# Will this change to a Trainium2 kernel pass its check?

The kernel runs 3 model parts in a row (ditxl, bertb, codegen350) on the 8 cores of one Trainium2 chip. It is written with Tile and Bass and kept as a source tree under src/, which a build step joins into one file. The check builds it, runs it in the instruction-level simulator with the race detector on, and compares the outputs with a reference. The source before the change passes.

## The change

~~~diff
--- a/src/codegen350/ff.py
+++ b/src/codegen350/ff.py
@@ -2,27 +2,32 @@
 from src.common.kernel import ACT
 from src.codegen350 import config as c
 HID, SHARE, SUM = 3, (4, 5), 6
-def up(k):
-    t, s, pe, act = k.t, k.s, k.pe, k.act
+def up(k, first, last_chunk):
+    t, s, pe = k.t, k.s, k.pe
     ps = k.bank(HID)[:, : 4 * c.B].rearrange("p (m b) -> p m b", m=4)
-    for m in range(4):
+    if first == 0:
+        pe.wait_ge(s.late_f, 32)
+    for m in range(first, last_chunk):
         for j in range(c.KC):
             last = pe.matmul(ps[:, m, :], t.c_wup[:, j, 128 * m : 128 * m + 128], t.c_hT[:, j, :], start=j == 0, stop=j == c.KC - 1)
-    last.then_inc(s.cf_pe, 1)
-    act.wait_ge(s.cf_pe, 1)
+    if last_chunk == 4:
+        last.then_inc(s.cf_pe, 1)
 def gelu(k):
     t, s = k.t, k.s
     ps = k.bank(HID)[:, : 4 * c.B].rearrange("p (m b) -> p m b", m=4)
+    k.act.wait_ge(s.cf_pe, 1)
     for m in range(4):
         k.act.activation(t.c_hid[:, m, :], ps[:, m, :], ACT.Gelu_apprx_tanh, bias=t.b_cols[:, 62 + m : 63 + m]).then_inc(s.cf_act, 1)
-def share(k):
-    t, s, pe, act, dve = k.t, k.s, k.pe, k.act, k.dve
+def share_start(k):
+    t, s, pe = k.t, k.s, k.pe
     pe.wait_ge(s.cl_dve, 13)
     for a in range(2):
         o, at = k.bank(SHARE[a])[: c.B, :], slice(512 * a, 512 * a + 512)
         pe.matmul(o, t.c_fr[:], t.c_bdn[:, at], start=True, stop=False, skip_group_check=True)
         for i in range(4):
             pe.matmul(o[:, 128 * i : 128 * i + 128], t.c_xm[:, (4 * a + i) % c.XC, :], t.ident[:], start=False, stop=False, skip_group_check=True)
+def share(k):
+    t, s, pe, act, dve = k.t, k.s, k.pe, k.act, k.dve
     for a in range(2):
         o, at = k.bank(SHARE[a])[: c.B, :], slice(512 * a, 512 * a + 512)
         for m in range(4):
--- a/src/codegen350/load.py
+++ b/src/codegen350/load.py
@@ -9,7 +9,7 @@
     return tile[:], src.rearrange("b h (p two) e -> (h p) b (two e)", two=2)
 def keys(k, i):
     issue(k, c.KEYS[i], [piece(k, "k_past", i, (k.t.c_k0, k.t.c_k1, k.t.c_k2, k.t.c_k3)[i])])
-COUNTS = {"late_f": 32, "late_v": 96}
+COUNTS = {"late_v": 96}
 def qkv(k):
     for i, n in enumerate("qkv"):
         k.sp.dma_start(k.t.c_wqkv[:, i], k.ins["codegen350_w_" + n].rearrange("(k p) n -> p k n", p=128)).then_inc(k.s.late_q, 16)
--- a/src/plan.py
+++ b/src/plan.py
@@ -41,10 +41,10 @@
 assert received_end <= EARLY_AT + 2 * 6912 and k0_end <= MIDDLE_AT and weights_end <= k0_at and over_wo_end <= ff_at and k1_end <= ff_at + 10368
 assert c_acts_end <= k2_at and acts_end <= FIRST_AT, (c_acts_end - k2_at, acts_end - FIRST_AT)
 assert FREE >= 0, FREE
-LOADED = {"late_f": {"c_wup", "c_wdn"}, "late_v": {"c_v0", "c_v1", "c_v2", "c_v3", "c_wo"}}
-LATE = LOADED["late_f"] | LOADED["late_v"]
-NEW = {"c_nmax", "c_mrow", "c_ps", "c_dd", "c_u", "c_mix", "c_hid", "c_part", "b_out"}
+LOADED = {"late_v": {"c_v0", "c_v1", "c_v2", "c_v3", "c_wo"}}
+LATE = LOADED["late_v"]
+NEW = {"c_nmax", "c_mrow", "c_ps", "c_dd", "c_u", "c_mix", "c_part", "b_out"}
 SUM = {"c_part", "c_pr", "c_blk", "c_y", "ident"}
 FIRST = {n for n, *_ in PLAN} - LATE - NEW - SUM | {"ident"}
-SECOND = NEW | LATE | {"c_sb", "c_nm", "c_p", "c_xm", "c_z", "c_v", "c_hT", "c_hrow", "c_fr", "c_bdn", "ones", "ident", "b_cols", "b_y"}
+SECOND = NEW | LATE | {"c_sb", "c_nm", "c_p", "c_xm", "c_z", "c_v", "c_hid", "c_wdn", "c_hrow", "c_fr", "c_bdn", "ones", "ident", "b_y"}
 
--- a/src/schedule.py
+++ b/src/schedule.py
@@ -85,21 +85,27 @@
     k.pe.wait_ge(k.s.bd_act, 5)
     k.pe.wait_ge(k.s.ro_act, 1)
     keys.turns(k, 6, (6, 7, 0))
+    k.pe.wait_ge(k.s.ro_act, 2)
+    keys.turns(k, 9, (4,))
+    k.pe.wait_ge(k.s.cr_dve, rot.COLUMNS)
+    keys.turns(k, 10, (5,))
     keys.turned(k, k.pe, 9)
+    keys.turns(k, 11, (6,))
+    keys.turned(k, k.pe, 12)
     down.residual(k, 1)
 def codegen350(k):
     cqkv.ln_start(k)
     down.down(k, 1, 7, 9)
     cqkv.ln_end(k)
-    k.pe.wait_ge(k.s.cl_act, 2)
+    k.pe.wait_ge(k.s.cr_dve, rot.ROT)
     k.pe.wait_ge(k.s.dn_dve, 18)
-    keys.turns(k, 9, (6, 7, 3))
-    k.pe.wait_ge(k.s.cr_dve, rot.ROT)
-    k.pe.wait_ge(k.s.ro_act, 2)
     cqkv.products(k)
-    keys.turned(k, k.pe, 12)
+    k.act.preload_act_table(ACT.Gelu_apprx_tanh)
+    cff.up(k, 0, 2)
+    scores.scores(k)
+    cff.up(k, 2, 4), cff.gelu(k)
+    k.act.preload_act_table_set("natural_log_exp_and_others")
     k.pe.wait_ge(k.s.cq_dve, 4)
-    scores.scores(k)
     for p in range(3):
         down.total(k, 1, p)
     out.rows(k, 1)
@@ -107,11 +113,10 @@
     scores.maximum(k)
     k.pe.wait_ge(k.s.ro_act, 4)
     bout.rows(k)
-    cff.up(k)
     scores.exps(k)
+    cff.share_start(k)
     k.pe.wait_ge(k.s.br_act, 1)
     scores.values(k)
-    cff.gelu(k)
     cff.share(k)
 def program(k):
     tc, nc, s, t = k.tc, k.nc, k.s, k.t
~~~

## Review

The change moves codegen350's up product, gelu and key turns, drops the late_f load count and reassigns c_hid, c_wdn and c_wup in the plan sets. What order of calls do lines 1 to 80 of src/schedule.py set?

~~~text
$ cat -n src/schedule.py | sed -n '1,80p'
1	from concourse import mybir
2	from src.bertb import ff, qkv as bqkv
3	from src.bertb import heads as bheads
4	from src.bertb import oproj as boproj
5	from src.bertb import out as bout
6	from src.codegen350 import ff as cff
7	from src.codegen350 import keys, rot, scores
8	from src.codegen350 import qkv as cqkv
9	from src import stream_order as stream
10	from src.codegen350.load import COUNTS
11	from src.plan import FIRST, LOADED, SECOND, SUM
12	from src.common import exchange, setup
13	from src.common.warm import warm
14	from src.ditxl import columns, down, heads, ln1, load, mod, oproj, out, own, qkv, up
15	BF, ACT = mybir.dt.bfloat16, mybir.ActivationFunctionType
16	def first_vectors(k):
17	    mod.silu(k)
18	    load.short_rows(k)
19	    columns.first_biases(k, 6)
20	    mod.first(k, 7)
21	    load.late_rows(k)
22	def start(k):
23	    k.act.preload_act_table_set("exp_and_others")
24	    setup.constants(k)
25	    load.early(k)
26	    qkv.fixed(k)
27	    mod.cond(k, 7)
28	    k.act.preload_act_table_set("natural_log_exp_and_others")
29	    ln1.ln1(k, lambda: first_vectors(k), lambda: mod.first_total(k, 7))
30	    mod.apply_first(k)
31	def ditxl(k):
32	    heads.run(k)
33	    oproj.send_mix(k)
34	    mod.second_total(k, 4)
35	    own.own_rows(k, 4)
36	    bqkv.columns(k, 4)
37	    oproj.project(k, 0), oproj.ln2_start(k, 0), oproj.ln2_end(k, 0), oproj.send_h2(k, 0)
38	    oproj.project(k, 1)
39	    up.up(k, 0)
40	    oproj.ln2_start(k, 1)
41	    up.up(k, 1)
42	    oproj.ln2_end(k, 1), oproj.send_h2(k, 1)
43	    k.act.preload_act_table(ACT.Gelu_apprx_tanh)
44	    up.up(k, 2)
45	    bqkv.fixed(k)
46	    down.residual(k, 0)
47	    down.down(k, 0, 0, 6)
48	    down.down(k, 0, 6, 9)
49	    down.total(k, 0, 0), bqkv.hand_over(k, 0)
50	    down.total(k, 0, 1), bqkv.hand_over(k, 1)
51	    for m in range(3):
52	        up.late(k, m, m + 1), up.gelu(k, 1, m, m + 1)
53	    k.act.preload_act_table_set("natural_log_exp_and_others")
54	def bertb(k):
55	    bqkv.products(k), bqkv.empty(k)
56	    bheads.run(k, lambda: (down.total(k, 0, 2), boproj.residual(k)))
57	    boproj.send_mix(k, 8)
58	    up.late(k, 3, 1)
59	    k.pe.wait_ge(k.s.at_mix, 8)
60	    keys.turns(k, 0, (0, 4, 5))
61	    keys.turned(k, k.pe, 3)
62	    boproj.project(k)
63	    up.late(k, 4, 2)
64	    boproj.ln_start(k)
65	    k.pe.wait_ge(k.s.up_act, 8)
66	    keys.turns(k, 3, (3,))
67	    boproj.ln_end(k)
68	    k.act.preload_act_table(ACT.Gelu_apprx_tanh)
69	    up.gelu(k, 1, 3, 1), up.gelu(k, 1, 4, 2)
70	    keys.turned(k, k.pe, 4)
71	    ff.up(k), ff.residual(k)
72	    k.act.preload_act_table_set("natural_log_exp_and_others")
73	    keys.turns(k, 4, (6, 7))
74	    ff.down(k)
75	    rot.ranks(k), rot.masks(k)
76	    keys.turned(k, k.pe, 6)
77	    ff.ln_start(k)
78	    down.down(k, 1, 0, 2)
79	    ff.ln_end(k)
80	    cqkv.hand_over(k)
~~~

What do lines 80 to 159 of src/schedule.py hold, in particular the old order of codegen350 and program?

~~~text
$ cat -n src/schedule.py | sed -n '80,159p'
80	    cqkv.hand_over(k)
81	    k.pool.wait_ge(k.s.x_hand_c, exchange.RECV)
82	    out.rows(k, 0)
83	    down.down(k, 1, 2, 7)
84	    rot.rotation(k, 5)
85	    k.pe.wait_ge(k.s.bd_act, 5)
86	    k.pe.wait_ge(k.s.ro_act, 1)
87	    keys.turns(k, 6, (6, 7, 0))
88	    keys.turned(k, k.pe, 9)
89	    down.residual(k, 1)
90	def codegen350(k):
91	    cqkv.ln_start(k)
92	    down.down(k, 1, 7, 9)
93	    cqkv.ln_end(k)
94	    k.pe.wait_ge(k.s.cl_act, 2)
95	    k.pe.wait_ge(k.s.dn_dve, 18)
96	    keys.turns(k, 9, (6, 7, 3))
97	    k.pe.wait_ge(k.s.cr_dve, rot.ROT)
98	    k.pe.wait_ge(k.s.ro_act, 2)
99	    cqkv.products(k)
100	    keys.turned(k, k.pe, 12)
101	    k.pe.wait_ge(k.s.cq_dve, 4)
102	    scores.scores(k)
103	    for p in range(3):
104	        down.total(k, 1, p)
105	    out.rows(k, 1)
106	def codegen350_end(k):
107	    scores.maximum(k)
108	    k.pe.wait_ge(k.s.ro_act, 4)
109	    bout.rows(k)
110	    cff.up(k)
111	    scores.exps(k)
112	    k.pe.wait_ge(k.s.br_act, 1)
113	    scores.values(k)
114	    cff.gelu(k)
115	    cff.share(k)
116	def program(k):
117	    tc, nc, s, t = k.tc, k.nc, k.s, k.t
118	    k.y0, k.y1 = nc.dram_tensor("y0_rows", [768, 1152], BF), nc.dram_tensor("y1_rows", [384, 768], BF)
119	    def store(*pairs):
120	        for arm in tc.SwitchCoreId([mybir.EngineType.SP], n=128):
121	            if arm.logical % 8 == 0:
122	                for out, src in pairs:
123	                    nc.sync.dma_start(out, src)
124	    used = lambda names: [v[:] for n, v in vars(t).items() if n in names]
125	    first = {(s.enda, 1): used(FIRST) + [k.psum[:]], (s.got0, 1): [k.y0[:, :]]}
126	    for n, tensors in LOADED.items():
127	        first[getattr(s, n), COUNTS[n]] = used(tensors)
128	    with tc.tile_critical(name="layers", done=first):
129	        stream.stream(k)
130	        start(k)
131	        ditxl(k)
132	        bertb(k)
133	        codegen350(k)
134	        k.dve.wait_ge(s.ro_act, 4)
135	        k.dve.wait_ge(s.ck_act, 6)
136	        k.dve.memset(t.c_nm[:], 0.0).then_inc(s.enda, 1)
137	        exchange.wait_rank0(k.sp, [s.x_y0_0, s.x_y0_1], 2, s.sent0, s.own0)
138	        k.sp.nop().then_inc(s.got0, 1)
139	    store((k.outs[0][:, :], k.y0[:, :]))
140	    with tc.tile_critical(name="codegen350", done={(s.end, 1): used(SECOND) + [k.psum[:]], (s.got1, 1): [k.y1[:, :]]}):
141	        codegen350_end(k)
142	        k.dve.memset(t.c_nm[:], 0.0).then_inc(s.end, 1)
143	        exchange.wait_rank0(k.sp, [s.x_y1_0], 1, s.sent1, s.own1)
144	        k.sp.nop().then_inc(s.got1, 1)
145	    with tc.tile_critical(name="sum", done={(s.end2, 1): used(SUM) + [k.psum[:]]}):
146	        cff.finish(k)
147	        k.sp.wait_ge(s.x_out, exchange.RECV)
148	        k.sp.nop().then_inc(s.end2, 1)
149	        k.pool.wait_ge(s.sent, 10 * exchange.SENT)
150	        k.pool.wait_ge(s.sent_h2, 6 * exchange.SENT)
151	        k.pool.wait_ge(s.sent_ff, 6 * exchange.SENT)
152	    store((k.outs[2].rearrange("t (r f) -> t r f", r=8), t.c_y[:]), (k.outs[1][:, :], k.y1[:, :]))
~~~

The change drops late_f from COUNTS in the load file. How are the late loads of codegen350 issued?

~~~text
$ cat -n src/codegen350/load.py | sed -n '1,60p'
1	from src.common.stream import issue
2	from src.codegen350 import config as c
3	def rows(k):
4	    t, sp, g = k.t, k.sp, lambda n: k.ins["codegen350_" + n]
5	    for dst, src in ((t.c_cs[:, 0, :], g("cos")[:, :]), (t.c_cs[:, 1, :], g("sin")[:, :]), (t.c_bdn[:], g("b_down").rearrange("(a d) -> a d", a=1))):
6	        sp.dma_start(dst, src).then_inc(k.s.rows_c, 16)
7	def piece(k, name, i, tile):
8	    src = k.ins["codegen350_" + name][c.PIECE * i : c.PIECE * (i + 1)]
9	    return tile[:], src.rearrange("b h (p two) e -> (h p) b (two e)", two=2)
10	def keys(k, i):
11	    issue(k, c.KEYS[i], [piece(k, "k_past", i, (k.t.c_k0, k.t.c_k1, k.t.c_k2, k.t.c_k3)[i])])
12	COUNTS = {"late_f": 32, "late_v": 96}
13	def qkv(k):
14	    for i, n in enumerate("qkv"):
15	        k.sp.dma_start(k.t.c_wqkv[:, i], k.ins["codegen350_w_" + n].rearrange("(k p) n -> p k n", p=128)).then_inc(k.s.late_q, 16)
16	def ff(k):
17	    for n in ("up", "down"):
18	        dst = k.t.c_wup if n == "up" else k.t.c_wdn
19	        k.sp.dma_start(dst[:], k.ins["codegen350_w_" + n].rearrange("(k p) n -> p k n", p=128)).then_inc(k.s.late_f, 16)
20	def values(k, i):
21	    k.sp.dma_start(*piece(k, "v_past", i, (k.t.c_v0, k.t.c_v1, k.t.c_v2, k.t.c_v3)[i])).then_inc(k.s.late_v, 16)
22	def out(k):
23	    src = k.ins["codegen350_w_o"].rearrange("(h e) n -> e h n", h=2)
24	    for i in range(2):
25	        k.sp.dma_start(k.t.c_wo[64 * i : 64 * i + 64], src).then_inc(k.s.late_v, 16)
~~~

Hazards so far: the HID bank 3 written before scores, share_start in banks 4 and 5 before values, the dropped wait on cl_act, the wait on cq_dve 4 now behind scores, the Gelu table. Which banks, waits and counts does the scores file use in scores, maximum, exps and values?

~~~text
$ cat -n src/codegen350/scores.py | sed -n '1,80p'
1	from src.common.kernel import ACT, ALU, AX, BF
2	from src.codegen350 import config as c
3	from src.codegen350.keys import key_t
4	S, TURN, SELF, ROW, SP, DEN, OUT = 0, 4, 5, 6, 7, 1, 2
5	def four(k, bank):
6	    return k.bank(bank)[:, : 4 * c.B].rearrange("p (i b) -> p i b", i=4)
7	def scores(k):
8	    t, s, pe, dve = k.t, k.s, k.pe, k.dve
9	    ps = four(k, S)
10	    pe.wait_ge(s.cq_dve, 3)
11	    for b in range(c.B):
12	        last = pe.matmul(ps[:, :, b], key_t(k, b), t.c_qbd[:, :, b], start=b == 0, stop=False, skip_group_check=True)
13	    last.then_inc(s.cs_pe, 1)
14	    dve.wait_ge(s.cs_pe, 1)
15	    for h in range(2):
16	        at = slice(64 * h, 64 * h + 64)
17	        dve.tensor_copy(t.c_sb[at], ps[at, 2 * h : 2 * h + 2, :]).then_inc(s.cs_dve, 1)
18	def maximum(k):
19	    t, s, pe, dve = k.t, k.s, k.pe, k.dve
20	    tp = k.bank(TURN, dt=BF)[: c.B, :256].rearrange("b (r n) -> b r n", r=2)
21	    own = k.bank(SELF)[: c.B, :2]
22	    pe.wait_ge(s.cs_dve, 2)
23	    pe.wait_ge(s.cq_dve, 4)
24	    pe.wait_ge(s.cq_act, 2)
25	    for r in range(2):
26	        pe.transpose(tp[:, r, :], t.c_sb[:, r, :], t.ident[:])
27	    for h in range(2):
28	        last = pe.matmul(own[:, h : h + 1], t.c_z[:, h, :], t.ones[:64, 0:1], start=True, stop=True)
29	    last.then_inc(s.cs_pe, 1)
30	    dve.wait_ge(s.cs_pe, 2)
31	    dve.reduce_max(t.c_nm[:], tp.rearrange("b r (h n) -> b h r n", h=2), axis=AX.XY, negate=True).then_inc(s.cs_dve, 1)
32	    dve.wait_ge(s.cs_dve, 3)
33	    dve.scalar_tensor_tensor(t.c_nmax[:], own, -1.0, t.c_nm[:], ALU.mult, ALU.min).then_inc(s.cs_dve, 1)
34	    row = k.bank(ROW)[0:1, : 2 * c.B].rearrange("p (h b) -> p h b", h=2)
35	    pe.wait_ge(s.cs_dve, 4)
36	    for h in range(2):
37	        last = pe.matmul(row[:, h, :], t.c_nmax[:, h : h + 1], t.ident[: c.B, : c.B], start=True, stop=True)
38	    last.then_inc(s.cs_pe, 1)
39	    dve.wait_ge(s.cs_pe, 3)
40	    dve.tensor_copy(t.c_mrow[:], row).then_inc(s.cs_dve, 1)
41	def exps(k):
42	    t, s, pe, act = k.t, k.s, k.pe, k.act
43	    ps, sp = four(k, S), k.bank(SP)[:, : 2 * c.B]
44	    flat = lambda v: v.rearrange("p h b -> p (h b)")
45	    pe.wait_ge(s.cs_dve, 5)
46	    for h in range(2):
47	        pe.matmul(ps, t.c_hrow[:, h, :], t.c_mrow[:, h : h + 1, :].to_broadcast([1, 4, c.B]), start=False, stop=h == 1, skip_group_check=True)
48	    pe.matmul(sp, t.ones[:64, :], flat(t.c_z[:]), start=True, stop=False)
49	    pe.matmul(sp, t.ones[0:1, :], flat(t.c_mrow[:]), start=False, stop=True).then_inc(s.cs_pe, 1)
50	    act.wait_ge(s.cs_pe, 4)
51	    for h in range(2):
52	        at = slice(64 * h, 64 * h + 64)
53	        act.activation(t.c_p[at, 2 * h : 2 * h + 2, :], ps[at, 2 * h : 2 * h + 2, :], ACT.Exp, scale=c.SCALE).then_inc(s.cs_act, 1)
54	    act.activation(flat(t.c_ps[:]), sp, ACT.Exp, scale=c.SCALE).then_inc(s.cs_act, 1)
55	def values(k):
56	    t, s, pe, act, dve = k.t, k.s, k.pe, k.act, k.dve
57	    den = k.bank(DEN)[:, : 2 * c.B].rearrange("p (h b) -> p h b", h=2)
58	    out = four(k, OUT)
59	    by_head = lambda v: v.rearrange("p (h r) b -> p h r b", h=2)
60	    pe.wait_ge(s.cs_act, 2)
61	    for r in range(2):
62	        last = pe.matmul(den, t.ones[:], by_head(t.c_p[:])[:, :, r, :], start=r == 0, stop=r == 1)
63	    last.then_inc(s.cs_pe, 1)
64	    for b in range(c.B):
65	        v = (t.c_v0, t.c_v1, t.c_v2, t.c_v3)[b // c.PIECE][:, b % c.PIECE, :]
66	        last = pe.matmul(out[:, :, b], v, t.c_p[:, :, b], start=True, stop=True)
67	    last.then_inc(s.cs_pe, 1)
68	    dve.wait_ge(s.cs_act, 3)
69	    dve.wait_ge(s.cs_pe, 5)
70	    dve.tensor_add(t.c_dd[:], den, t.c_ps[:]).then_inc(s.cs_dve, 1)
71	    act.wait_ge(s.cs_dve, 6)
72	    act.activation(t.c_dd[:], t.c_dd[:], ACT.Ln).then_inc(s.cs_act, 1)
73	    act.wait_ge(s.cs_act, 4)
74	    act.activation(t.c_dd[:], t.c_dd[:], ACT.Exp, scale=-1.0).then_inc(s.cs_act, 1)
75	    dve.wait_ge(s.cq_act, 2)
76	    dve.tensor_mul(t.c_u[:], t.c_ps[:64], t.c_v[:]).then_inc(s.cs_dve, 1)
77	    o = by_head(out)
78	    dve.wait_ge(s.cs_pe, 6)
79	    dve.wait_ge(s.cs_dve, 7)
80	    dve.tensor_add(t.c_u[:], t.c_u[:], o[:64, :, 0, :]).then_inc(s.cs_dve, 1)
~~~

Which banks, waits and counts do ln_start, ln_end and products of the qkv file use?

~~~text
$ cat -n src/codegen350/qkv.py | sed -n '1,80p'
1	from src.common import exchange
2	from src.common.kernel import ALU
3	from src.common.norm_t import Norm, affine, center, mean_pe, scaled, variance
4	from src.codegen350 import config as c
5	BANKS = {"q": 0, "k": 4, "v": 5, "qr": 1, "kr": 2}
6	STATS = (6, 7)
7	def hand_over(k):
8	    k.pool.wait_ge(k.s.bd_dve, 11)
9	    exchange.gather(k, k.t.c_ya[:], k.t.b_y[:], k.s.x_hand_c, "R p k l -> S p R k l")
10	def ln(k):
11	    t, s = k.t, k.s
12	    base = {"pe": 0, "dve": 1, "act": -1}
13	    return Norm(t.c_x[:], t.c_x[:], t.c_c[:], t.c_sq[:], t.c_rstd[:], t.c_t[:], t.eps5[:], c.D, STATS, (s.cl_pe, s.cl_dve, s.cl_act), base, c.SUMS)
14	def ln_start(k):
15	    t, s, m = k.t, k.s, ln(k)
16	    k.dve.wait_ge(s.x_hand_c, exchange.RECV)
17	    for i in range(2):
18	        k.dve.tensor_copy(t.c_x[:, :, 48 * i : 48 * i + 48], t.c_ya[:, 6 + i, :, :]).then_inc(s.cl_dve, 1)
19	    k.pe.wait_ge(s.cl_dve, 2)
20	    mean_pe(k, m, 1), center(k, m, 1)
21	def ln_end(k):
22	    t, s, m = k.t, k.s, ln(k)
23	    variance(k, m, 1), scaled(k, m, 1)
24	    affine(k, m, 1, t.c_hT[:], t.b_cols[:, 46:54], t.b_cols[:, 54:62], [j % c.XC for j in range(c.KC)])
25	    k.dve.tensor_scalar(t.c_xm[:], t.c_x[:], t.c_first[:], None, ALU.mult).then_inc(s.cl_dve, 1)
26	def products(k):
27	    t, s, pe, dve, act = k.t, k.s, k.pe, k.dve, k.act
28	    for i, n in enumerate("qkv"):
29	        ps = k.bank(BANKS[n])[:, : c.B]
30	        if i == 0:
31	            pe.wait_ge(s.late_q, 48)
32	        for j in range(c.KC):
33	            if i == 0:
34	                pe.wait_ge(s.cl_dve, 5 + j)
35	            last = pe.matmul(ps, t.c_wqkv[:, i, j, :], t.c_hT[:, j, :], start=j == 0, stop=j == c.KC - 1)
36	        last.then_inc(s.cq_pe, 1)
37	    act.wait_ge(s.cq_pe, 3)
38	    for h in range(2):
39	        act.copy(t.c_v[:, h, :], k.bank(BANKS["v"])[64 * h : 64 * h + 64, : c.B]).then_inc(s.cq_act, 1)
40	    qr = k.bank(BANKS["qr"])[:, : 4 * c.B].rearrange("p (i b) -> p i b", i=4)
41	    kr = k.bank(BANKS["kr"])[:, : 2 * c.B].rearrange("p (h b) -> p h b", h=2)
42	    dve.wait_ge(s.cq_pe, 1)
43	    dve.tensor_copy(t.c_q[:], k.bank(BANKS["q"])[:, : c.B]).then_inc(s.cq_dve, 1)
44	    pe.wait_ge(s.cq_dve, 1)
45	    for i in range(4):
46	        last = pe.matmul(qr[:, i, :], t.c_rot4[:, i, :], t.c_q[:], start=True, stop=True)
47	    last.then_inc(s.cq_pe, 1)
48	    dve.wait_ge(s.cq_pe, 2)
49	    dve.tensor_copy(t.c_k[:], k.bank(BANKS["k"])[:, : c.B]).then_inc(s.cq_dve, 1)
50	    dve.wait_ge(s.cq_pe, 4)
51	    dve.tensor_copy(t.c_qbd[:], qr).then_inc(s.cq_dve, 1)
52	    pe.wait_ge(s.cq_dve, 2)
53	    for h in range(2):
54	        last = pe.matmul(kr[:, h, :], t.c_rot4[:, 2 * h, :], t.c_k[:], start=True, stop=True)
55	    last.then_inc(s.cq_pe, 1)
56	    dve.wait_ge(s.cq_pe, 5)
57	    dve.wait_ge(s.cq_dve, 3)
58	    own = t.c_qbd[:64].rearrange("p (h r) b -> p h r b", h=2)[:, :, 0, :]
59	    dve.tensor_mul(t.c_z[:], own, kr[:64]).then_inc(s.cq_dve, 1)
~~~

The diff shows only part of the feed-forward file. What do share and finish wait on, and which banks do they use?

~~~text
$ cat -n src/codegen350/ff.py | sed -n '1,70p'
1	from src.common import exchange
2	from src.common.kernel import ACT
3	from src.codegen350 import config as c
4	HID, SHARE, SUM = 3, (4, 5), 6
5	def up(k):
6	    t, s, pe, act = k.t, k.s, k.pe, k.act
7	    ps = k.bank(HID)[:, : 4 * c.B].rearrange("p (m b) -> p m b", m=4)
8	    for m in range(4):
9	        for j in range(c.KC):
10	            last = pe.matmul(ps[:, m, :], t.c_wup[:, j, 128 * m : 128 * m + 128], t.c_hT[:, j, :], start=j == 0, stop=j == c.KC - 1)
11	    last.then_inc(s.cf_pe, 1)
12	    act.wait_ge(s.cf_pe, 1)
13	def gelu(k):
14	    t, s = k.t, k.s
15	    ps = k.bank(HID)[:, : 4 * c.B].rearrange("p (m b) -> p m b", m=4)
16	    for m in range(4):
17	        k.act.activation(t.c_hid[:, m, :], ps[:, m, :], ACT.Gelu_apprx_tanh, bias=t.b_cols[:, 62 + m : 63 + m]).then_inc(s.cf_act, 1)
18	def share(k):
19	    t, s, pe, act, dve = k.t, k.s, k.pe, k.act, k.dve
20	    pe.wait_ge(s.cl_dve, 13)
21	    for a in range(2):
22	        o, at = k.bank(SHARE[a])[: c.B, :], slice(512 * a, 512 * a + 512)
23	        pe.matmul(o, t.c_fr[:], t.c_bdn[:, at], start=True, stop=False, skip_group_check=True)
24	        for i in range(4):
25	            pe.matmul(o[:, 128 * i : 128 * i + 128], t.c_xm[:, (4 * a + i) % c.XC, :], t.ident[:], start=False, stop=False, skip_group_check=True)
26	    for a in range(2):
27	        o, at = k.bank(SHARE[a])[: c.B, :], slice(512 * a, 512 * a + 512)
28	        for m in range(4):
29	            if a == 0:
30	                pe.wait_ge(s.cf_act, m + 1)
31	            pe.matmul(o, t.c_hid[:, m, :], t.c_wdn[:, m, at], start=False, stop=False, skip_group_check=True)
32	    pe.wait_ge(s.cs_dve, 10)
33	    for a in range(2):
34	        o, at = k.bank(SHARE[a])[: c.B, :], slice(512 * a, 512 * a + 512)
35	        for h in range(2):
36	            last = pe.matmul(o, t.c_mix[:, h, :], t.c_wo[:, h, at], start=False, stop=h == 1, skip_group_check=True)
37	        last.then_inc(s.cf_pe, 1)
38	    act.wait_ge(s.cf_pe, 2)
39	    act.copy(t.c_part[:, :512], k.bank(SHARE[0])[: c.B, :]).then_inc(s.cf_act, 1)
40	    dve.wait_ge(s.cf_pe, 3)
41	    dve.tensor_copy(t.c_part[:, 512:], k.bank(SHARE[1])[: c.B, :]).then_inc(s.cf_dve, 1)
42	def finish(k):
43	    t, s, pe, dve, pool = k.t, k.s, k.pe, k.dve, k.pool
44	    pool.wait_ge(s.cf_act, 5)
45	    pool.wait_ge(s.cf_dve, 1)
46	    exchange.scatter(k, t.c_pr[:], t.c_part[:], s.x_part, "R t (S f) -> S t R f")
47	    ps = k.bank(SUM)[: c.B, :128]
48	    pe.wait_ge(s.x_part, exchange.RECV)
49	    for r in range(8):
50	        last = pe.matmul(ps, t.ident[: c.B, : c.B], t.c_pr[:, r, :], start=r == 0, stop=r == 7)
51	    last.then_inc(s.cf_pe, 1)
52	    dve.wait_ge(s.cf_pe, 4)
53	    dve.tensor_copy(t.c_blk[:], ps).then_inc(s.cf_dve, 1)
54	    pool.wait_ge(s.cf_dve, 2)
55	    exchange.gather(k, t.c_y[:], t.c_blk[:], s.x_out, "R t f -> S t R f")
~~~

The down product of the ditxl layer runs beside the moved calls. Which banks and counts does its down file use for down, residual and total?

~~~text
$ cat -n src/ditxl/down.py | sed -n '1,80p'
1	from src.common import exchange
2	from src.common.kernel import ALU
3	from src.common.stream import RING
4	from src.ditxl import config as c
5	BANKS = ((0, 4, 5), (1, 2, 3))
6	SUM_BANKS = ((6, 7, 6), (1, 2, 3))
7	def down(k, u, first, last_chunk):
8	    t, s, pe, dve = k.t, k.s, k.pe, k.dve
9	    if first == 0:
10	        if u == 0:
11	            for i in (c.WDN, c.WDN + 1):
12	                pe.wait_ge(k.ring[i % RING], 16 * (i // RING + 1))
13	            pe.wait_ge(s.op_act, 12)
14	        else:
15	            dve.wait_ge(s.sent_ff, 3 * exchange.SENT)
16	    for m in range(first, last_chunk):
17	        if m >= 3:
18	            pe.wait_ge(s.dn_dve, 9 * u + m - 2)
19	        ps = k.bank(BANKS[u][m % 3])[:, :384]
20	        for j, n in enumerate(c.CHUNKS):
21	            if m == 0:
22	                pe.wait_ge(s.up_act, 5 * u + j + 1)
23	            mm = pe.matmul(ps, t.d_wdn[:n, j, 128 * m : 128 * m + 128], t.d_hid[:n, j, :], start=j == 0, stop=j == 4)
24	        mm.then_inc(s.dn_pe, 1)
25	        dve.wait_ge(s.dn_pe, 9 * u + m + 1)
26	        dve.tensor_copy(t.d_part[:, :, m, :], ps.rearrange("p (s l) -> p s l", s=8)).then_inc(s.dn_dve, 1)
27	        if m % 3 == 2:
28	            p = m // 3
29	            k.pool.wait_ge(s.dn_dve, 9 * u + m + 1)
30	            f = slice(m - 2, m + 1)
31	            exchange.scatter(k, (t.d_pr0, t.d_pr1)[u][:, :, f, :], t.d_part[:, :, f, :], getattr(s, f"x_ff_{u}{p}"), "R p S m l -> S p R m l", s.sent_ff)
32	def residual(k, u):
33	    t, dve = k.t, k.dve
34	    dve.tensor_tensor(t.d_r[:, u], t.d_r[:, u], t.d_mbd[:].unsqueeze(2).to_broadcast([128, c.KC, c.L]), ALU.add).then_inc(k.s.rd_dve, 1)
35	def total(k, u, p):
36	    t, s, pe, dve = k.t, k.s, k.pe, k.dve
37	    ps = k.bank(SUM_BANKS[u][p])[:, : 3 * c.L]
38	    f = slice(3 * p, 3 * p + 3)
39	    pe.wait_ge(getattr(s, f"x_ff_{u}{p}"), exchange.RECV)
40	    if u == 0:
41	        pe.wait_ge(s.up_act, 5)
42	        if p == 2:
43	            pe.wait_ge(s.rd_dve, 4)
44	    else:
45	        pe.wait_ge(s.dn_dve, 18)
46	    for r in range(8):
47	        mm = pe.matmul(ps, t.ident[:], (t.d_pr0, t.d_pr1)[u][:, r, f, :], start=r == 0, stop=r == 7)
48	    mm.then_inc(s.rd_pe, 1)
49	    dve.wait_ge(s.rd_pe, 3 * u + p + 1)
50	    if p == 0:
51	        dve.wait_ge(s.rd_dve, 10 * u + 1)
52	    for m in range(3):
53	        j = 3 * p + m
54	        dve.scalar_tensor_tensor(t.d_y[:, u, j, :], ps[:, c.L * m : c.L * m + c.L], t.d_mod[:, 3, j : j + 1], t.d_r[:, u, j, :], ALU.mult, ALU.add).then_inc(s.rd_dve, 1)
~~~

SUM_BANKS on line 6 of the down file sets bank 3 for total(k,1,2), which is also HID; late_f now comes earlier on PE. What is the complete order of stream issues?

~~~text
$ grep -rnE . src/stream_order.py
1:from src.bertb import load as b
2:from src.codegen350 import load as g
3:from src.common.exchange import RECV
4:from src.ditxl import load as d
5:def stream(k):
6:    s, wait = k.s, k.sp.wait_ge
7:    d.first(k)
8:    d.rows(k)
9:    d.second(k)
10:    b.rows(k)
11:    b.first(k)
12:    g.rows(k)
13:    g.keys(k, 2)
14:    wait(s.x_mix0, RECV)
15:    b.up(k, 0)
16:    wait(s.at_pv, 2)
17:    wait(s.x_h2_02, RECV)
18:    b.up(k, 1)
19:    wait(s.x_hand1, RECV)
20:    wait(s.op_pe, 10)
21:    b.up(k, 2), b.up(k, 3), g.keys(k, 3), b.down(k, 0), g.keys(k, 0)
22:    wait(s.x_bmix, RECV)
23:    b.down(k, 1), b.down(k, 2)
24:    wait(s.rd_pe, 3)
25:    b.down(k, 3)
26:    wait(s.bo_pe, 3)
27:    g.qkv(k)
28:    wait(s.up_pe, 10)
29:    g.keys(k, 1)
30:    wait(s.bu_pe, 3)
31:    g.ff(k)
32:    wait(s.x_hand_c, RECV)
33:    wait(s.bd_pe, 2)
34:    for i in range(4):
35:        g.values(k, i)
36:    g.out(k)
37:    wait(s.late_v, 96)
~~~

The down file shows no PE wait on cf_act before total(k,1,2) writes bank 3. How does the race detector judge unordered PSUM accesses?

~~~text
$ grep -rnE '[Rr]ace.{0,60}(detect|PSUM|psum|happens|order)|vector clock|happens-before' lib/concourse
(library or docs, not printed)
~~~

Which lines in src/ wait for or increment cf_act, cf_pe or late_f, as a complete list?

~~~text
$ grep -rnE 'cf_act|cf_pe|late_f' src
src/common/sems.py:12:    "rows_c cr_pe cr_dve ck_pe ck_act ck_dve x_hand_c cl_pe cl_dve cl_act cq_pe cq_dve cq_act cs_pe cs_dve cs_act cf_pe cf_act cf_dve x_part x_out"
src/common/sems.py:14:NAMES = ["su_pool", "su_fix", "enda", "got0", "end", "got1", "end2", "late_q", "late_f", "late_v", "sent", "sent_h2", "sent_ff", "sent0", "own0", "sent1", "own1", "at_pe", "at_max", "at_row", "at_exp", "at_pv", "at_mix", *DITXL, *BERTB, *CODEGEN350, *STREAM]
src/plan.py:44:LOADED = {"late_f": {"c_wup", "c_wdn"}, "late_v": {"c_v0", "c_v1", "c_v2", "c_v3", "c_wo"}}
src/plan.py:45:LATE = LOADED["late_f"] | LOADED["late_v"]
src/codegen350/ff.py:11:    last.then_inc(s.cf_pe, 1)
src/codegen350/ff.py:12:    act.wait_ge(s.cf_pe, 1)
src/codegen350/ff.py:17:        k.act.activation(t.c_hid[:, m, :], ps[:, m, :], ACT.Gelu_apprx_tanh, bias=t.b_cols[:, 62 + m : 63 + m]).then_inc(s.cf_act, 1)
src/codegen350/ff.py:30:                pe.wait_ge(s.cf_act, m + 1)
src/codegen350/ff.py:37:        last.then_inc(s.cf_pe, 1)
src/codegen350/ff.py:38:    act.wait_ge(s.cf_pe, 2)
src/codegen350/ff.py:39:    act.copy(t.c_part[:, :512], k.bank(SHARE[0])[: c.B, :]).then_inc(s.cf_act, 1)
src/codegen350/ff.py:40:    dve.wait_ge(s.cf_pe, 3)
src/codegen350/ff.py:44:    pool.wait_ge(s.cf_act, 5)
src/codegen350/ff.py:51:    last.then_inc(s.cf_pe, 1)
src/codegen350/ff.py:52:    dve.wait_ge(s.cf_pe, 4)
src/codegen350/load.py:12:COUNTS = {"late_f": 32, "late_v": 96}
src/codegen350/load.py:19:        k.sp.dma_start(dst[:], k.ins["codegen350_w_" + n].rearrange("(k p) n -> p k n", p=128)).then_inc(k.s.late_f, 16)
~~~

src/ gives PE a wait on cf_act in share alone. The lib/ search pointed to the stub race_detector.pyi. What rule does it state?

~~~text
$ grep -rnE . lib/concourse/race_detector.pyi
(library or docs, not printed)
~~~

The late_f load is issued behind bu_pe. Where are bu_pe and bd_pe incremented?

~~~text
$ grep -rnE 'bd_act|bd_dve|bu_pe|bd_pe' src/bertb
src/bertb/ff.py:28:        last.then_inc(s.bu_pe, 1)
src/bertb/ff.py:29:        act.wait_ge(s.bu_pe, q + 1)
src/bertb/ff.py:34:    dve.tensor_tensor(t.b_x1b[:], t.b_x1[:], t.b_cols[:, c.B_DOWN : c.B_DOWN + 6].unsqueeze(2).to_broadcast([128, c.KC, c.L]), ALU.add).then_inc(s.bd_dve, 1)
src/bertb/ff.py:48:                last.then_inc(s.bd_pe, 1)
src/bertb/ff.py:49:    dve.wait_ge(s.bd_dve, 1)
src/bertb/ff.py:51:        dve.wait_ge(s.bd_pe, g + 1)
src/bertb/ff.py:54:        dve.tensor_tensor(t.b_r[:, f, :], out, t.b_x1b[:, f, :], ALU.add).then_inc(s.bd_dve, 1)
src/bertb/ff.py:57:    return Norm(t.b_r[:], t.b_rb[:], t.b_c[:], t.b_sq[:], t.b_rstd[:], t.b_t[:], t.eps5[:], c.D, STATS, (s.bd_pe, s.bd_dve, s.bd_act), {"pe": 2, "dve": 1, "act": 0})
src/bertb/out.py:7:    pe.wait_ge(s.bd_dve, 11)
~~~

The bertb lines show bu_pe and bd_pe incremented on code placed before codegen350, so late_f has no visible later dependency. The stub has a race class for unordered accesses of two engines to one PSUM bank in the same 32-partition quadrant, reads included. The open question for the check: does it report bank 3 between gelu and total(k,1,2)?

## Verdict

1. The change moves up and gelu into codegen350, before total(k,1,p). HID is bank 3 (ff.py line 4); SUM_BANKS[1][2] is also bank 3 (down.py line 6).
2. Before, up and gelu ran in codegen350_end, after the totals.
3. Now ACT reads bank 3 in gelu after cf_pe 1. PE then waits on cq_dve 4, x_ff_1p and dn_dve 18 and writes bank 3 in total(k,1,2). The complete grep of cf_act shows its one PE wait in share, later. cq_dve 4 comes from DVE work behind PE and DVE counts. Nothing read orders gelu before the write. The total takes the first 3*L columns, HID the first 4*B, so bytes overlap too; unread hid values can be overwritten.
4. Closed: up(0,2) follows dn_dve 18, so down's chunk 8 has left bank 3.
5. Closed: share_start follows cs_dve 5, after reduce_max reads bank 4.
6. Closed: late_f totals 2*16=32. SP issues key 1 after up_pe 10 and c_wup after bu_pe 3, ahead of x_hand_c.
7. Open, weighed lower: the Gelu table switch.
8. The bank 3 conflict weighs most: likely reported as a race.

Forecast: data race.

## The check

~~~text
tile_stack_ditxl_bertb_codegen350.py: 43 modules, 1822 lines
E   concourse.bass_interp.WorkerRaceCondition: Worker process crashed during simulation: 1 (exit code 1), 3 (exit code 1), 5 (exit code 1), 6 (exit code 1)
E   Worker 1 raised bass_rust.PsumBankConflict: PSUM bank conflict (core 0): PE WRITE(banks) and the earlier Activation READ(banks) both use PSUM bank 3, partitions 0-31, and nothing orders them: the earlier instruction is Activation instruction #105 and engine PE is only synchronized with Activation instructions through #99. Two engines may not access one 2048-byte PSUM bank within the same 32-partition quadrant at the same time, reads included and whether or not their bytes overlap (here partitions 0-127 on Activation and 0-127 on PE): the bank is one single-ported RAM per partition and the hardware does not arbitrate. On trn2 the NEFF runs to completion and NRT reports TRAINIUM_NC_ERROR_TYPE_PSUM_COLLISION (NRT_EXEC_COMPLETED_WITH_ERR, code 1004), a colliding read can return corrupted data and a colliding Activation or DVE write is mostly dropped; measured for every pairing of a PE write, an Activation read or write and a DVE read or write in one block, clean across quadrants and across banks. Order the two with a semaphore wait, or put them on different banks. (neuron-cc's schedu
E   Prior Instruction I-4714 : ACT Activation out=[dt.bfloat16@timed_kernel/c_hid_242_set+288:[[384, 128], [1, 96]]] in=[dt.float32@banks_set+1824:[[4096, 128], [1, 96]], dt.float32@timed_kernel/b_cols_124_set+65:[[74, 128], [1, 1]], 1, 0] func=ActivationFunctionType.Gelu_apprx_tanh  update:S[cf_act]++1 layer=timed_kernel
E   Current Instruction I-4748 :  PE Matmult wait:S[dn_dve]>=18 out=[dt.float32@banks_set+1536:[[4096, 128], [1, 144]]] in=[dt.bfloat16@timed_kernel/d_pr1_158_set+288:[[3456, 128], [1, 144]], dt.bfloat16@timed_kernel/ident_94_set:[[128, 128], [1, 128]]] start_tensor_calc=True stop_tensor_calc=False tile_size=(128, 128) tile_position=(0, 0)  layer=timed_kernel
E   Prior READ AP: PhysicalAccessPattern(ap=[[4096, 128], [1, 96]], offset=1824, dtype=dt.float32, dynamic_ap_info=None, memref='banks', memsetref='banks_set', shape_register=None, bass_ap=None)
E   Current WRITE AP: PhysicalAccessPattern(ap=[[4096, 128], [1, 144]], offset=1536, dtype=dt.float32, dynamic_ap_info=None, memref='banks', memsetref='banks_set', shape_register=None, bass_ap=None)
E   Prior Instruction Traceback:
E     File "test_sim_stack_ditxl_bertb_codegen350.py", line 1161, in test_tile_stack_ditxl_bertb_codegen350
E       _rtest()
E     File "test_sim_stack_ditxl_bertb_codegen350.py", line 867, in test_tile_stack_ditxl_bertb_codegen350
E       _ret = tile_stack_ditxl_bertb_codegen350_kernel(tc, ins, outs)
E     File "src/main.py:27, in tile_stack_ditxl_bertb_codegen350_kernel
E       schedule__program(k)
E     File "src/schedule.py:138, in schedule__program
E       schedule__codegen350(k)
E     File "src/schedule.py:106, in schedule__codegen350
E       codegen350_ff__up(k, 2, 4), codegen350_ff__gelu(k)
E     File "src/codegen350/ff.py:20, in codegen350_ff__gelu
E       k.act.activation(t.c_hid[:, m, :], ps[:, m, :], common_kernel__ACT.Gelu_apprx_tanh, bias=t.b_cols[:, 62 + m : 63 + m]).then_inc(s.cf_act, 1)
E   Current Instruction Traceback:
E     File "test_sim_stack_ditxl_bertb_codegen350.py", line 1161, in test_tile_stack_ditxl_bertb_codegen350
E       _rtest()
E     File "test_sim_stack_ditxl_bertb_codegen350.py", line 867, in test_tile_stack_ditxl_bertb_codegen350
E       _ret = tile_stack_ditxl_bertb_codegen350_kernel(tc, ins, outs)
E     File "src/main.py:27, in tile_stack_ditxl_bertb_codegen350_kernel
E       schedule__program(k)
E     File "src/schedule.py:138, in schedule__program
E       schedule__codegen350(k)
E     File "src/schedule.py:110, in schedule__codegen350
E       ditxl_down__total(k, 1, p)
E     File "src/ditxl/down.py:47, in ditxl_down__total
E       mm = pe.matmul(ps, t.ident[:], (t.d_pr0, t.d_pr1)[u][:, r, f, :], start=r == 0, stop=r == 7)
E   (The other workers' errors are in this exception's `raised`, and on stderr.)
1 failed
~~~

## Finding the cause

The check confirmed the conflict: PE in total(k,1,2) against the ACT gelu read in bank 3. Bank 4 is a candidate, released to PE by cq_dve 2 after c_k is copied. Where else is SUM_BANKS used, and which files name a bank 4?

~~~text
$ grep -rnE 'SUM_BANKS|BANKS? = |, TURN, SELF|k\.bank\([0-9]' src
src/ditxl/down.py:5:BANKS = ((0, 4, 5), (1, 2, 3))
src/ditxl/down.py:6:SUM_BANKS = ((6, 7, 6), (1, 2, 3))
src/ditxl/down.py:37:    ps = k.bank(SUM_BANKS[u][p])[:, : 3 * c.L]
src/ditxl/up.py:5:BANKS = (1, 2, 3, 6, 7)
src/ditxl/qkv.py:4:TILE_BANK = (6, 7, 0, 1, 2, 3)
src/ditxl/qkv.py:5:V_BANK = (4, 5)
src/ditxl/qkv.py:6:TURN_BANK = ((6, 0), (2, 6))
src/ditxl/out.py:4:BANKS = ((0, 4), (1, 2))
src/ditxl/ln1.py:16:    slot, xh = k.bank(3 * (j % 2), 3), t.d_xh[:, j % 3, :]
src/ditxl/ln1.py:22:    slot = k.bank(3 * (j % 2), 3)[:, : 128 * c.KC].rearrange("p (f n) -> p f n", n=128)
src/common/arena.py:4:BANK = 512
src/common/arena.py:5:BANKS = 8
src/bertb/qkv.py:6:BANKS = (0, 4, 5)
src/bertb/heads.py:6:O_BANKS = (6, 7)
src/bertb/out.py:4:BANK = 2
src/codegen350/scores.py:4:S, TURN, SELF, ROW, SP, DEN, OUT = 0, 4, 5, 6, 7, 1, 2
src/codegen350/qkv.py:5:BANKS = {"q": 0, "k": 4, "v": 5, "qr": 1, "kr": 2}
~~~

SUM_BANKS is used on line 37 of src/ditxl/down.py alone. Bank 4 last holds the key product, read into c_k by DVE at cq_dve 2; PE waits for cq_dve 4 before the totals. Does the kernel pass with the third total of u=1 in bank 4?

The message names Activation in gelu (src/codegen350/ff.py line 20) reading PSUM bank 3, and the PE matmul of total(k,1,2) (src/ditxl/down.py line 47) writing bank 3. Line 110 of src/schedule.py calls total after line 106 has called gelu. PE is synchronized with Activation through #99, while the gelu read is #105. PE waits for cq_dve 4, the x_ff_1p receive and dn_dve 18; none follows gelu, and PE meets cf_act in share only. The change set this off by moving up and gelu ahead of the totals, while SUM_BANKS[1][2] and HID both remained 3. Bank 4 is free at that point: its key product is read before cq_dve 2, and maximum writes it only after rows(k,1) has waited for rd_dve 20.

~~~diff
--- a/src/ditxl/down.py
+++ b/src/ditxl/down.py
@@ -3,7 +3,7 @@
 from src.common.stream import RING
 from src.ditxl import config as c
 BANKS = ((0, 4, 5), (1, 2, 3))
-SUM_BANKS = ((6, 7, 6), (1, 2, 3))
+SUM_BANKS = ((6, 7, 6), (1, 2, 4))
 def down(k, u, first, last_chunk):
     t, s, pe, dve = k.t, k.s, k.pe, k.dve
     if first == 0:
~~~

The bank 3 conflict should go away, and total(k,1,2) in bank 4 is ordered on both sides by cq_dve 4 and rd_dve 20. The kernel likely passes; the remaining risk is the early c_hid write over bertb bytes, whose offsets were not summed.

~~~text
tile_stack_ditxl_bertb_codegen350.py: 43 modules, 1822 lines
Relative error of output 0 in the simulator: 2.491e-03
Relative error of output 1 in the simulator: 5.698e-03
Relative error of output 2 in the simulator: 7.306e-03
1 passed
~~~

## Why

The change moved up and gelu of src/codegen350/ff.py ahead of the three calls of total(k, 1, p) in src/schedule.py. HID in src/codegen350/ff.py and SUM_BANKS[1][2] in src/ditxl/down.py both named PSUM bank 3. The PE write in total(k, 1, 2) was not ordered behind Activation's reads in gelu: the PE waits between the two, on cq_dve, x_ff_1p and dn_dve, did not follow gelu, and PE waits for cf_act later, in share. The check raised PsumBankConflict on this pair; with that total in bank 4, the kernel passed.

Here the shared bank 3 failed where no PE wait followed gelu's reads before the total's write; it held where the total came first and PE awaited its DVE reads through rd_dve before up, and the kernel also passed with the total in bank 4.

Read before the verdict: src/schedule.py:1-80, src/schedule.py:80-159, src/codegen350/load.py:1-60, src/codegen350/scores.py:1-80, src/codegen350/qkv.py:1-80, src/codegen350/ff.py:1-70, src/ditxl/down.py:1-80.
